# Will this change to a Trainium2 kernel pass its check?

The kernel runs 3 model parts in a row (bertl, olmo1, exaone) on the 8 cores of one Trainium2 chip. It is written with Tile and Bass and kept as a source tree under src/, which a build step joins into one file. The check builds it, runs it in the instruction-level simulator with the race detector on, and compares the outputs with a reference. The source before the change passes.

## The change

~~~diff
--- a/src/bertl/attention.py
+++ b/src/bertl/attention.py
@@ -1,6 +1,6 @@
 from src.bertl import plan
 from src.bertl.config import BV
-from src.common.banks import half_words, hold, turn, work
+from src.common.banks import half_words, hold, keep_warm, turn, work
 from src.common.kit import ACT, ALU, X
 UNITS = 12
 AHEAD = 3
@@ -20,6 +20,7 @@
             j, h = head_rows(i)
             t = i % 3
             k.pe.wait_ge(k.free[b], r)
+            keep_warm(k, b, 1)
             k.pe.matmul(k.bank[b][:, :384], k.t["q"][h, j, t * 128 : t * 128 + 128], k.t["k"][h, j, :], start=True, stop=True).then_inc(k.ready[b])
         u = i - AHEAD
         if 0 <= u < UNITS:
--- a/src/bertl/ffn.py
+++ b/src/bertl/ffn.py
@@ -1,16 +1,18 @@
 from src.bertl import plan
 from src.bertl.config import BD, BU, TOK
-from src.common.banks import hold, work
+from src.common.banks import hold, keep_warm, work
 from src.common.kit import ACT, ALU
 from src.common.stream import fetched, rows_view, slot
 def up(k):
-    k.pe.wait_ge(k.sem("b_h1"), 8)
     for q in range(8):
         w = rows_view(slot(k, plan.N_UP + q), 8, 512)
         fetched(k, k.pe, plan.N_UP + q)
         for a in range(2):
             b, r = work(plan.W_UP + 2 * q + a)
             k.pe.wait_ge(k.free[b], r)
+            if q + a == 0:
+                keep_warm(k, b, 10)
+                k.pe.wait_ge(k.sem("b_h1"), 8)
             for z in range(2):
                 i = 2 * a + z
                 for m in range(8):
--- a/src/bertl/norm_a.py
+++ b/src/bertl/norm_a.py
@@ -5,7 +5,7 @@
 def run(k):
     x1, root, vec = k.t["x1"], k.t["rstd"], k.t["b_vec"]
     norms.center(k, x1[:], x1[:], 8, TOK, plan.L_NORM_A)
-    norms.deviation(k, x1[:], k.t["sq"][:], root, k.t["ones_h"][:, 0, :], k.t["eps"][:, EPS : EPS + 1], 8, TOK, plan.L_NORM_A + 1, 0)
+    norms.deviation(k, x1[:], k.t["sq"][:], root, k.t["ones_h"][:, 0, :], k.t["eps"][:, EPS : EPS + 1], 8, TOK, plan.L_NORM_A + 1, 0, warm=6)
     k.dve.wait_ge(k.sem("rooted"), 1)
     k.dve.tensor_tensor(x1[:], x1[:], over_tiles(root[:, 1, :], 8), ALU.mult).then_inc(k.sem("b_normed"))
     k.act.wait_ge(k.sem("b_normed"), 1)
--- a/src/bertl/norm_m.py
+++ b/src/bertl/norm_m.py
@@ -2,9 +2,10 @@
 from src.bertl.config import BM, EPS, GM, TOK
 from src.common import norms
 from src.common.banks import emptied, hold
-from src.common.kit import ACT, ALU, over_tiles
+from src.common.kit import ACT, ALU, EXP_LN, over_tiles
 def run(k):
     y, root, vec = k.t["y"], k.t["rstd"], k.t["b_vec"]
+    k.act.preload_act_table_set(EXP_LN)
     for m in range(8):
         k.pe.wait_ge(*(emptied(k, hold, plan.L_DOWN + m // 4) if m % 4 == 3 else (k.sem("b_y"), m - m // 4 + 1)))
         norms.mean_tile(k, y, k.t["ones_f"][:], 8, m, TOK, plan.L_NORM_M)
--- a/src/bertl/oproj.py
+++ b/src/bertl/oproj.py
@@ -1,7 +1,7 @@
 from src.bertl import plan
 from src.bertl.config import BO, TOK
 from src.common import norms
-from src.common.banks import emptied, hold, work
+from src.common.banks import emptied, hold, keep_warm, work
 from src.common.exchange import ARRIVED, scatter
 from src.common.kit import ALU
 from src.common.stream import fetched, rows_view, slot
@@ -14,10 +14,12 @@
     mixr = k.t["mixr"][:].rearrange("p (b g) (j c) -> p b g j c", b=2, j=2)
     for i in range(2):
         fetched(k, k.pe, plan.N_O + i)
-    k.pe.wait_ge(k.sem("r_b_mix"), ARRIVED)
     for m in range(8):
         b, r = work(plan.W_OUT + m)
         k.pe.wait_ge(k.free[b], r)
+        if m == 0:
+            keep_warm(k, b, 10)
+            k.pe.wait_ge(k.sem("r_b_mix"), ARRIVED)
         for kk in range(8):
             w = rows_view(slot(k, plan.N_O + kk // 4), 4, 1024)
             mm = k.pe.matmul(k.bank[b][:, :TOK], w[:, kk % 4, m * 128 : m * 128 + 128], mixr[:, :, kk // 2, kk % 2, :], start=kk == 0, stop=kk == 7)
--- a/src/bertl/turn_x.py
+++ b/src/bertl/turn_x.py
@@ -1,11 +1,13 @@
 from src.bertl import plan
-from src.common.banks import emptied, filled, half_words, turn
+from src.common.banks import emptied, filled, half_words, keep_warm, turn
 def block_positions(k):
-    k.pe.wait_ge(k.sem("tab_done"), 1)
+    k.pe.wait_ge(k.sem("tab_done"), 2)
     for t in range(3):
         b, r = turn(plan.T_X + t)
+        k.pe.wait_ge(k.free[b], r)
+        if t == 0:
+            keep_warm(k, b, 6)
         k.pe.wait_ge(k.sem(f"b_x_in{t}"), 16)
-        k.pe.wait_ge(k.free[b], r)
         out = half_words(k, b)
         for m in range(8):
             last = k.pe.transpose(out[:, m * 128 : m * 128 + 128], k.t["xb"][:, t, m * 128 : m * 128 + 128], k.tab["ident"])
--- a/src/common/arena.py
+++ b/src/common/arena.py
@@ -22,7 +22,6 @@
     "mean64": (10528, [128, 128], F32),
     "hid3": (11040, [128, 4, 16], BF),
     "one_col": (11168, [128, 1], F32),
-    "unused": (11200, [128, 1], F32),
 }
 BERTL = {
     "tab_f": (0, [128, 612], F32),
--- a/src/common/banks.py
+++ b/src/common/banks.py
@@ -13,6 +13,9 @@
     k.free = [k.sem(f"free{b}") for b in range(8)]
 def half_words(k, b):
     return k.bank[b].bitcast(BF)
+def keep_warm(k, b, n):
+    for _ in range(n):
+        k.pe.matmul(k.bank[b], k.tab["ident"], k.t["tab"][:, :512], start=True, stop=True)
 def filled(k, ring, u):
     b, r = ring(u)
     return k.ready[b], r + 1
--- a/src/common/constants.py
+++ b/src/common/constants.py
@@ -1,16 +1,17 @@
 from src.common.banks import half_words, turn
-from src.common.kit import ACT
+from src.common.kit import EXP_LN
 from src.common.tables import CAST, CAST_COLS
 EPS = (1e-5, 1e-6)
 def fetch(k):
     table = k.nc.inline_tensor(CAST)
-    k.act.dma_start(out=k.t["tab_f"][:], in_=table[:, :]).then_inc(k.sem("tab_in"), 16)
+    k.act.dma_start(out=k.t["tab_f"][:, :128], in_=table[:, :128]).then_inc(k.sem("ident_in"), 16)
+    k.act.dma_start(out=k.t["tab_f"][:, 128:], in_=table[:, 128:]).then_inc(k.sem("tab_in"), 16)
 def make(k):
+    k.dve.wait_ge(k.sem("ident_in"), 16)
+    k.dve.tensor_copy(k.t["tab"][:, :128], k.t["tab_f"][:, :128]).then_inc(k.sem("tab_done"))
     k.dve.wait_ge(k.sem("tab_in"), 16)
-    k.dve.tensor_copy(k.t["tab"][:], k.t["tab_f"][:]).then_inc(k.sem("tab_done"))
-    k.dve.memset(k.t["unused"][:], 1.0).then_inc(k.sem("tab_done"))
-    k.act.wait_ge(k.sem("tab_done"), 2)
-    k.act.activation(k.t["unused"][:], k.t["unused"][:], ACT.Ln)
+    k.dve.tensor_copy(k.t["tab"][:, 128:], k.t["tab_f"][:, 128:]).then_inc(k.sem("tab_done"))
+    k.act.preload_act_table_set(EXP_LN)
     k.dve.memset(k.t["ones_g"][:], 1 / 2048)
     k.dve.memset(k.t["one_row"][:], 1.0)
     k.dve.memset(k.t["one_col"][:], 1.0)
--- a/src/common/kit.py
+++ b/src/common/kit.py
@@ -3,6 +3,7 @@
 ACT, ALU, X = mybir.ActivationFunctionType, mybir.AluOpType, mybir.AxisListType.X
 GROUPS = [list(range(8))]
 CORES = 8
+EXP_LN = "natural_log_exp_and_others"
 class Kit:
     def __init__(self, tc, ins, outs):
         self.tc, self.nc, self.ins, self.outs = tc, tc.nc, ins, outs
--- a/src/common/norms.py
+++ b/src/common/norms.py
@@ -1,4 +1,4 @@
-from src.common.banks import emptied, filled, hold
+from src.common.banks import emptied, filled, hold, keep_warm
 from src.common.kit import ACT, ALU, over_tiles
 def mean_tile(k, x, ones, n, m, tok, u):
     b, r = hold(u)
@@ -11,12 +11,13 @@
     b, r = hold(u)
     k.dve.wait_ge(*filled(k, hold, u))
     k.dve.tensor_tensor(out, x, over_tiles(k.bank[b][:, :tok], n), ALU.subtract).then_inc(k.free[b])
-def deviation(k, x, sq, root, ones, eps, n, tok, u, nth):
+def deviation(k, x, sq, root, ones, eps, n, tok, u, nth, warm=0):
     k.act.wait_ge(*emptied(k, hold, u - 1))
     k.act.activation(sq, x, ACT.Square).then_inc(k.sem("squared"))
     b, r = hold(u)
     ps = k.bank[b][:, :tok]
     k.pe.wait_ge(k.free[b], r)
+    keep_warm(k, b, warm)
     k.pe.wait_ge(k.sem("squared"), nth + 1)
     for m in range(n):
         mm = k.pe.matmul(ps, ones, sq[:, m, :], start=m == 0, stop=m == n - 1)
--- a/src/exaone/final.py
+++ b/src/exaone/final.py
@@ -1,15 +1,15 @@
 from src.common.banks import emptied, half_words, turn
 from src.common.kit import ALU
 from src.exaone.config import GM
-from src.exaone.project_out import summed
+from src.exaone.project_out import normed
 from src.tail import base
 def run(k):
-    summed(k, "fin", k.t["d3e"], "r_e_d", GM, 1)
+    normed(k, "fin", GM, 1)
     k.dve.wait_ge(k.sem("e_x31"), 2)
     k.dve.tensor_tensor(k.t["y2"][:], k.t["t3"][:], k.t["x31"][:], ALU.add).then_inc(k.sem("e_y2"))
     k.pe.wait_ge(k.sem("e_y2"), 1)
     for z in range(2):
-        u = base("fin", ring=1) + z
+        u = base("fin_norm", ring=1) + z
         b, r = turn(u)
         k.pe.wait_ge(k.free[b], r)
         for m in range(8):
@@ -21,6 +21,6 @@
         copy = k.act.copy(out, src) if z == 0 else k.dve.tensor_copy(out, src)
         copy.then_inc(k.free[b])
     for z in range(2):
-        k.pool.wait_ge(*emptied(k, turn, base("fin", ring=1) + z))
+        k.pool.wait_ge(*emptied(k, turn, base("fin_norm", ring=1) + z))
     k.pool.sem_inc(k.sem("y2_done"), 1)
 
--- a/src/exaone/keys.py
+++ b/src/exaone/keys.py
@@ -2,7 +2,7 @@
 from src.common.stream import fetched, slot
 from src.olmo1 import plan as before
 def run(k, j):
-    z, u = j // 4, before.T_KEYS + j
+    z, u = j // 4, (before.T_KEYS, before.T_KEYS_2)[j // 4] + j % 4
     b, r = turn(u)
     s = slot(k, before.N_KEYS + z).rearrange("p (b a d) -> p b a d", b=8, a=8)
     out = half_words(k, b)
--- a/src/exaone/loads.py
+++ b/src/exaone/loads.py
@@ -13,7 +13,7 @@
         out.append(Load([(v[:, :4], src[:, :4]), (v[:, 4:], src[:, 4:])], release[z]))
     return out
 def keys(k):
-    return cache(k, before.N_KEYS, tensors(k)["k_past"], [filled(k, turn, before.T_KEYS + 4 * z + 3) for z in range(2)])
+    return cache(k, before.N_KEYS, tensors(k)["k_past"], [filled(k, turn, u + 3) for u in (before.T_KEYS, before.T_KEYS_2)])
 def weight_loads(k):
     w = tensors(k)
     out = [block(k, plan.N_Q, w["w_q"], 16, 256, None)]
--- a/src/exaone/project_out.py
+++ b/src/exaone/project_out.py
@@ -4,7 +4,7 @@
 from src.common.kit import ACT, ALU, X, over_tiles, over_tokens
 from src.common.stream import fetched, rows_view, slot
 from src.exaone import plan
-from src.exaone.config import EPS
+from src.exaone.config import EPS, GA
 from src.exaone.query import rows_in
 from src.tail import base
 def part(k, step, x, tiles, n, out, every, arrival):
@@ -28,10 +28,10 @@
 def ffn_part(k):
     k.pe.wait_ge(*emptied(k, work, base("gu3")))
     part(k, "d3", k.t["hid3"], 4, plan.N_DOWN, k.t["d3m"], k.t["d3e"], "r_e_d")
-def summed(k, step, every, arrival, gain, nth):
+def summed(k, step, every, arrival, nth):
     u = base(step)
     b, r = work(u)
-    y, t3, root = k.bank[b][:, :256], k.t["t3"], k.t["root3"]
+    y = k.bank[b][:, :256]
     k.pe.wait_ge(k.sem(arrival), ARRIVED)
     k.pe.wait_ge(k.free[b], r)
     for s in range(8):
@@ -41,18 +41,27 @@
     k.act.activation(k.t["sq3"][:].rearrange("p m b -> p (m b)"), y, ACT.Square).then_inc(k.sem("e_rms"))
     k.dve.wait_ge(k.sem("e_rms"), 2 * nth + 1)
     k.dve.tensor_reduce(k.t["part3"][:], k.t["sq3"][:].rearrange("p m b -> p b m"), X, ALU.add).then_inc(k.sem("e_rms"))
-    b2, r2 = work(u + 1)
+def normed(k, step, gain, nth):
+    u = base(step)
+    b, r = work(u)
+    y, t3, root = k.bank[b][:, :256], k.t["t3"], k.t["root3"]
+    u2 = base(step + "_norm")
+    b2, r2 = work(u2)
     k.pe.wait_ge(k.sem("e_rms"), 2 * nth + 2)
     k.pe.wait_ge(k.free[b2], r2)
     k.pe.matmul(k.bank[b2][:, :16], k.t["ones_g"][:], k.t["part3"][:], start=True, stop=True).then_inc(k.ready[b2])
-    rsqrt(k, k.bank[b2][:, :16], root[:, 0, :16], root[:, 1, :16], k.t["eps"][:, EPS : EPS + 1], filled(k, work, u + 1), k.free[b2], emptied(k, work, u + 1), k.sem("e_root"))
+    rsqrt(k, k.bank[b2][:, :16], root[:, 0, :16], root[:, 1, :16], k.t["eps"][:, EPS : EPS + 1], filled(k, work, u2), k.free[b2], emptied(k, work, u2), k.sem("e_root"))
     k.dve.wait_ge(k.sem("e_root"), nth + 2)
     k.dve.tensor_tensor(t3[:], y.rearrange("p (m b) -> p m b", m=16), over_tiles(root[:, 1, :16], 16), ALU.mult).then_inc(k.free[b])
     k.dve.wait_ge(*emptied(k, work, u))
     k.dve.tensor_tensor(t3[:], t3[:], over_tokens(k.t["e_vec"][:, gain : gain + 16], 16), ALU.mult).then_inc(k.sem("e_t3"))
     k.dve.wait_ge(k.sem("e_t3"), nth + 1)
+def sum_attention(k):
+    summed(k, "x31", k.t["o3e"], "r_e_o", 0)
+def sum_ffn(k):
+    summed(k, "fin", k.t["d3e"], "r_e_d", 1)
 def after_attention(k):
-    summed(k, "x31", k.t["o3e"], "r_e_o", 0, 0)
+    normed(k, "x31", GA, 0)
     k.dve.tensor_tensor(k.t["x31b"][:], k.t["t3"][:], rows_in(k), ALU.add).then_inc(k.sem("e_x31"))
     k.dve.tensor_tensor(k.t["x31"][:], k.t["t3"][:], rows_in(k), ALU.add).then_inc(k.sem("e_x31"))
 
--- a/src/olmo1/down.py
+++ b/src/olmo1/down.py
@@ -8,7 +8,7 @@
     b, r = work(base("down", t, n))
     if n == 0:
         for i in range(4, 8):
-            k.pe.wait_ge(*emptied(k, work, base("gu", t // 2, i)))
+            k.pe.wait_ge(*emptied(k, work, base("gate", t // 2, i)))
     k.pe.wait_ge(k.free[b], r)
     for kk in range(8):
         if n == 0 and kk % 2 == 0:
--- a/src/olmo1/gate_up.py
+++ b/src/olmo1/gate_up.py
@@ -1,27 +1,33 @@
-from src.common.banks import emptied, work
+from src.common.banks import emptied, keep_warm, work
 from src.common.exchange import ARRIVED
 from src.common.kit import ACT, ALU
 from src.common.stream import fetched, rows_view, slot
 from src.olmo1 import plan
 from src.tail import base
-def start(k, half):
-    k.pe.wait_ge(k.sem(f"r_o_h{half}"), ARRIVED)
-def tile(k, half, i):
+def gate(k, half, i):
+    b, r = work(base("gate", half, i))
+    k.pe.wait_ge(k.free[b], r)
+    if i == 0:
+        if half == 0:
+            keep_warm(k, b, 8)
+        k.pe.wait_ge(k.sem(f"r_o_h{half}"), ARRIVED)
+    project(k, half, i, 0, k.bank[b])
+def project(k, half, i, z, ps):
     x = k.t["ht"][:, half].rearrange("p s m (t c) -> p m t s c", t=2)
-    b, r = work(base("gu", half, i))
+    n = plan.N_GU + i // 2 * 2 + z
+    fetched(k, k.pe, n)
+    w = rows_view(slot(k, n), 16, 256)
+    for m in range(16):
+        mm = k.pe.matmul(ps[:, z * 256 : z * 256 + 256], w[:, m, i % 2 * 128 : i % 2 * 128 + 128], x[:, m], start=m == 0, stop=m == 15)
+    return mm
+def up(k, half, i):
+    b, r = work(base("gate", half, i))
     ps = k.bank[b]
-    k.pe.wait_ge(k.free[b], r)
-    for z in range(2):
-        n = plan.N_GU + i // 2 * 2 + z
-        fetched(k, k.pe, n)
-        w = rows_view(slot(k, n), 16, 256)
-        for m in range(16):
-            mm = k.pe.matmul(ps[:, z * 256 : z * 256 + 256], w[:, m, i % 2 * 128 : i % 2 * 128 + 128], x[:, m], start=m == 0, stop=m == 15)
-    mm.then_inc(k.ready[b])
+    project(k, half, i, 1, ps).then_inc(k.ready[b])
     n = half * 8 + i
     k.act.wait_ge(k.ready[b], r + 1)
     if n >= 2:
-        k.act.wait_ge(*emptied(k, work, base("gu", (n - 2) // 8, (n - 2) % 8)))
+        k.act.wait_ge(*emptied(k, work, base("gate", (n - 2) // 8, (n - 2) % 8)))
     k.act.activation(k.t["gate"][:, n % 2, :], ps[:, :256], ACT.Silu).then_inc(k.sem("o_gate"))
     k.dve.wait_ge(k.sem("o_gate"), n + 1)
     k.dve.tensor_tensor(k.t["hid2"][:, i, :], k.t["gate"][:, n % 2, :], ps[:, 256:], ALU.mult).then_inc(k.free[b])
--- a/src/olmo1/loads.py
+++ b/src/olmo1/loads.py
@@ -12,7 +12,7 @@
         out.append(block(k, plan.N_O + i, w["w_o"][i * 256 : i * 256 + 256, :], 2, 2048, filled(k, work, plan.W_OUT + 7)))
     for q in range(4):
         for z, n in enumerate(("w_gate", "w_up")):
-            out.append(block(k, plan.N_GU + 2 * q + z, w[n][:, q * 256 : q * 256 + 256], 16, 256, filled(k, work, base("gu", 1, 2 * q + 1))))
+            out.append(block(k, plan.N_GU + 2 * q + z, w[n][:, q * 256 : q * 256 + 256], 16, 256, filled(k, work, base("gate", 1, 2 * q + 1))))
     for i in range(4):
         out.append(block(k, plan.N_DOWN + i, w["w_down"][i * 256 : i * 256 + 256, :], 2, 2048, filled(k, work, base("down", 3, 3))))
     return out
--- a/src/olmo1/norm_m.py
+++ b/src/olmo1/norm_m.py
@@ -4,19 +4,21 @@
 from src.common.kit import ALU, over_tiles, over_tokens
 from src.olmo1 import plan
 from src.olmo1.config import EPS, GM
-def run(k, half):
-    x, c, root = k.t["x2"][:, :, half * 32 : half * 32 + 32], k.t["c2"][:, half], k.t["root2"]
-    u = plan.L_NORM_M + 2 * half
-    for m in range(16):
-        if m % 4 == 0:
-            k.pe.wait_ge(*emptied(k, work, plan.W_OUT + 4 * half + m // 4))
+def mean(k, half, g):
+    x, u = k.t["x2"][:, :, half * 32 : half * 32 + 32], plan.L_NORM_M + 2 * half
+    k.pe.wait_ge(*emptied(k, work, plan.W_OUT + 4 * half + g))
+    for m in range(4 * g, 4 * g + 4):
         norms.mean_tile(k, x, k.t["ones_g"][:], 16, m, 32, u)
-    norms.center(k, x, c, 16, 32, u)
+    if g == 3:
+        norms.center(k, x, k.t["c2"][:, half], 16, 32, u)
+def scale(k, half):
+    c, root, u = k.t["c2"][:, half], k.t["root2"], plan.L_NORM_M + 2 * half
     norms.deviation(k, c, k.t["sq2"][:, half], root, k.t["ones_h"][:, 1, :], k.t["eps"][:, EPS : EPS + 1], 16, 32, u + 1, plan.NTH + 1 + half)
+    k.dve.wait_ge(k.sem("squared"), plan.NTH + 2 + half)
+    k.dve.tensor_tensor(c, c, over_tokens(k.t["o_vec"][:, GM : GM + 16], 32), ALU.mult).then_inc(k.sem("o_normed"))
     k.dve.wait_ge(k.sem("rooted"), plan.NTH + 2 + half)
-    k.dve.tensor_tensor(c, c, over_tiles(root[:, 1, :32], 16), ALU.mult).then_inc(k.sem("o_normed"))
     k.dve.wait_ge(k.sem("o_normed"), half + 1)
-    k.dve.tensor_tensor(k.t["hb"][:, half], c, over_tokens(k.t["o_vec"][:, GM : GM + 16], 32), ALU.mult).then_inc(k.sem("o_hb"))
+    k.dve.tensor_tensor(k.t["hb"][:, half], c, over_tiles(root[:, 1, :32], 16), ALU.mult).then_inc(k.sem("o_hb"))
     k.pool.wait_ge(k.sem("o_hb"), half + 1)
     gather(k, k.t["ht"][:, half].rearrange("p s m c -> p s (m c)"), k.t["hb"][:, half].rearrange("p m c -> p (m c)"), f"r_o_h{half}", "R p f -> S p R f")
 
--- a/src/olmo1/oproj.py
+++ b/src/olmo1/oproj.py
@@ -1,26 +1,27 @@
-from src.common.banks import work
+from src.common.banks import keep_warm, work
 from src.common.exchange import ARRIVED
 from src.common.kit import ALU
 from src.common.stream import fetched, rows_view, slot
 from src.olmo1 import plan
-def run(k, half):
+def run(k, half, g):
     mixr = k.t["mixr2"][:, half].rearrange("p s (j c) -> p s j c", j=2)
-    if half == 0:
-        for i in range(8):
-            fetched(k, k.pe, plan.N_O + i)
-    k.pe.wait_ge(k.sem(f"r_o_mix{half}"), ARRIVED)
-    for g in range(4):
-        b, r = work(plan.W_OUT + 4 * half + g)
-        k.pe.wait_ge(k.free[b], r)
-        for a in range(4):
-            m = 4 * g + a
-            for kk in range(16):
-                w = rows_view(slot(k, plan.N_O + kk // 2), 2, 2048)
-                mm = k.pe.matmul(k.bank[b][:, a * 32 : a * 32 + 32], w[:, kk % 2, m * 128 : m * 128 + 128], mixr[:, kk // 2, kk % 2, :], start=kk == 0, stop=kk == 15)
-        mm.then_inc(k.ready[b])
-        k.dve.wait_ge(k.ready[b], r + 1)
-        own = slice(32 + half * 32, 64 + half * 32)
-        ps = k.bank[b][:, :128].rearrange("p (m c) -> p m c", m=4)
-        res = k.t["y0"][:, g % 2 * 4 : g % 2 * 4 + 4, own]
-        k.dve.tensor_tensor(k.t["x2"][:, 4 * g : 4 * g + 4, half * 32 : half * 32 + 32], ps, res, ALU.add).then_inc(k.free[b])
+    b, r = work(plan.W_OUT + 4 * half + g)
+    k.pe.wait_ge(k.free[b], r)
+    if g == 0:
+        if half == 0:
+            keep_warm(k, b, 8)
+            for i in range(8):
+                fetched(k, k.pe, plan.N_O + i)
+        k.pe.wait_ge(k.sem(f"r_o_mix{half}"), ARRIVED)
+    for a in range(4):
+        m = 4 * g + a
+        for kk in range(16):
+            w = rows_view(slot(k, plan.N_O + kk // 2), 2, 2048)
+            mm = k.pe.matmul(k.bank[b][:, a * 32 : a * 32 + 32], w[:, kk % 2, m * 128 : m * 128 + 128], mixr[:, kk // 2, kk % 2, :], start=kk == 0, stop=kk == 15)
+    mm.then_inc(k.ready[b])
+    k.dve.wait_ge(k.ready[b], r + 1)
+    own = slice(32 + half * 32, 64 + half * 32)
+    ps = k.bank[b][:, :128].rearrange("p (m c) -> p m c", m=4)
+    res = k.t["y0"][:, g % 2 * 4 : g % 2 * 4 + 4, own]
+    k.dve.tensor_tensor(k.t["x2"][:, 4 * g : 4 * g + 4, half * 32 : half * 32 + 32], ps, res, ALU.add).then_inc(k.free[b])
 
--- a/src/olmo1/plan.py
+++ b/src/olmo1/plan.py
@@ -7,8 +7,9 @@
 T_VEC = before.T_NEXT
 T_TRIG = T_VEC + 1
 T_KEYS = before.T_END
-T_ATT = T_KEYS + 8
-T_END = T_ATT + 8
+T_ATT = T_KEYS + 4
+T_KEYS_2 = T_ATT + 8
+T_END = T_KEYS_2 + 4
 L_NORM = before.L_END
 L_MIX = L_NORM + 2
 L_NORM_M = L_MIX + 4
--- a/src/olmo1/qkv.py
+++ b/src/olmo1/qkv.py
@@ -1,4 +1,4 @@
-from src.common.banks import emptied, filled, turn, work
+from src.common.banks import emptied, filled, keep_warm, turn, work
 from src.common.exchange import ARRIVED
 from src.common.kit import ACT, ALU
 from src.common.stream import rows_view, slot
@@ -8,8 +8,11 @@
 PAIRS = "q0 k0 q1 k1".split()
 def run(k):
     nat = k.t["nt"][:].rearrange("p s m (t c) -> p m t s c", t=4)
+    b, r = work(AT["q0"])
+    k.pe.wait_ge(k.sem("o_folded"), 24)
+    k.pe.wait_ge(k.free[b], r)
+    keep_warm(k, b, 6)
     k.pe.wait_ge(k.sem("r_o_n"), ARRIVED)
-    k.pe.wait_ge(k.sem("o_folded"), 24)
     k.dve.wait_ge(k.sem("r_o_n"), ARRIVED)
     k.dve.wait_ge(*emptied(k, turn, plan.T_TRIG))
     for name in plan.QKV_ORDER:
--- a/src/schedule.py
+++ b/src/schedule.py
@@ -61,6 +61,7 @@
 def body(k, pid):
     constants.fetch(k)
     constants.fetch_rows(k, k.act, k.t["b_raw"], [b_tensors(k)[n] for n in B_VECTORS], "b_vec_in")
+    k.pool.wait_ge(k.sem("full1"), 32)
     constants.fetch_rows(k, k.pool, k.t["o_raw"], [o_tensors(k)[n] for n in ("g_a", "g_m")], "o_vec_in")
     o_loads.fetch_small(k)
     e_loads.fetch_small(k)
@@ -101,21 +102,30 @@
 def olmo1(k):
     o_handoff.run(k)
     b_rows.run(k)
-    for j in range(8):
+    for j in range(4):
         e_keys.run(k, j)
     o_qkv.run(k)
     o_attention.run(k)
-    for half in range(2):
-        o_oproj.run(k, half)
-        o_norm_m.run(k, half)
-def gate_up(k, half, i):
-    if i == 0:
-        o_gate_up.start(k, half)
-    o_gate_up.tile(k, half, i)
-STEPS = {"gu": gate_up, "down": o_down.run, "red": o_reduce.run, "rows": o_reduce.rows}
+    for j in range(4, 8):
+        e_keys.run(k, j)
+    for g in range(4):
+        o_oproj.run(k, 0, g)
+        if g:
+            o_norm_m.mean(k, 0, g - 1)
+    o_norm_m.mean(k, 0, 3)
+    for g in range(4):
+        o_oproj.run(k, 1, g)
+        if g == 1:
+            o_norm_m.scale(k, 0)
+        if g:
+            o_norm_m.mean(k, 1, g - 1)
+    o_norm_m.mean(k, 1, 3)
+    o_norm_m.scale(k, 1)
+STEPS = {"gate": o_gate_up.gate, "up": o_gate_up.up, "down": o_down.run, "red": o_reduce.run, "rows": o_reduce.rows}
 STEPS |= {"hand_over": e_query.hand_over, "project": e_query.project, "head_norm": e_query.head_norm, "rotate": e_query.rotate}
 STEPS |= {"score": e_softmax.score, "weights": e_softmax.weights, "mix3": e_values.mix, "mixed": e_values.mixed}
-STEPS |= {"o3": e_out.attention_part, "x31": e_out.after_attention, "gu3": e_ffn.run, "d3": e_out.ffn_part, "fin": e_final.run}
+STEPS |= {"o3": e_out.attention_part, "x31": e_out.sum_attention, "x31_norm": e_out.after_attention, "gu3": e_ffn.run}
+STEPS |= {"d3": e_out.ffn_part, "fin": e_out.sum_ffn, "fin_norm": e_final.run}
 def end(k):
     k.pool.wait_ge(k.sem("sent"), 16 * 9)
     k.pool.wait_ge(k.sem("credits_out"), 32)
--- a/src/tail.py
+++ b/src/tail.py
@@ -1,13 +1,13 @@
 from src.olmo1 import plan
-GATES = [("gu", 1, i) for i in range(8)]
-DOWNS = [[("down", t, n) for n in range(4)] for t in range(4)]
-ORDER = [("gu", 0, i) for i in range(8)] + DOWNS[0] + DOWNS[1][:2] + [("red", 0), ("hand_over",)] + DOWNS[1][2:] + [("rows", 0), GATES[0]]
-ORDER += [("project",), GATES[1], ("head_norm",), ("red", 1), ("rotate",), ("rows", 1), GATES[2], ("score",), GATES[3], ("weights",), GATES[4], ("mix3",), GATES[5]]
-ORDER += [("mixed",), ("o3",), GATES[6], GATES[7], ("x31",)] + DOWNS[2] + [("gu3",), DOWNS[3][0], ("d3",), DOWNS[3][1], ("red", 2), DOWNS[3][2], ("rows", 2), DOWNS[3][3]]
-ORDER += [("fin",), ("red", 3), ("rows", 3)]
-USES = {"gu": (1, 0, 0), "down": (1, 0, 0), "red": (1, 0, 0), "rows": (0, 2, 0), "hand_over": (0, 0, 0), "project": (2, 0, 0), "head_norm": (1, 0, 0)}
-USES |= {"rotate": (1, 0, 0), "score": (1, 0, 2), "weights": (0, 1, 0), "mix3": (1, 0, 2), "mixed": (1, 0, 0), "o3": (1, 0, 0), "x31": (2, 0, 0)}
-USES |= {"gu3": (1, 0, 0), "d3": (1, 0, 0), "fin": (2, 2, 0)}
+G = [[(z, 1, i) for z in ("gate", "up")] for i in range(8)]
+D = [[("down", t, n) for n in range(4)] for t in range(4)]
+ORDER = [(z, 0, i) for i in range(8) for z in ("gate", "up")] + D[0] + D[1][:2] + [("red", 0), ("hand_over",)] + D[1][2:] + [("rows", 0), *G[0]]
+ORDER += [("project",), G[1][0], ("head_norm",), G[1][1], ("rotate",), G[2][0], ("score",), G[2][1], ("red", 1), G[3][0], ("weights",), G[3][1], ("mix3",)]
+ORDER += [*G[4], ("rows", 1), ("mixed",), ("o3",), *G[5], G[6][0], ("x31",), G[6][1], ("x31_norm",), G[7][0], ("gu3",), G[7][1], ("d3",), *D[2]]
+ORDER += [("fin",), D[3][0], ("fin_norm",), D[3][1], ("red", 2), D[3][2], ("rows", 2), D[3][3], ("red", 3), ("rows", 3)]
+USES = {"gate": (1, 0, 0), "up": (0, 0, 0), "down": (1, 0, 0), "red": (1, 0, 0), "rows": (0, 2, 0), "hand_over": (0, 0, 0), "project": (2, 0, 0)}
+USES |= {"head_norm": (1, 0, 0), "rotate": (1, 0, 0), "score": (1, 0, 2), "weights": (0, 1, 0), "mix3": (1, 0, 2), "mixed": (1, 0, 0), "o3": (1, 0, 0)}
+USES |= {"x31": (1, 0, 0), "x31_norm": (1, 0, 0), "gu3": (1, 0, 0), "d3": (1, 0, 0), "fin": (1, 0, 0), "fin_norm": (1, 2, 0)}
 BASE = {}
 _at = (plan.W_END, plan.T_END, plan.L_END)
 for _step in ORDER:
~~~

## Review

The change moves PSUM turns, adds warm-up matmuls and splits steps of the tail. In what order are the steps emitted in src/schedule.py?

~~~text
$ cat -n src/schedule.py | sed -n '48,125p'
48	    done = {(k.sem("r_y0"), AT_RANK0): [k.dram["y0"][:, :]], (k.sem("y0_own"), 16): [k.dram["y0"][:, :]], (k.sem("y2_done"), 1): [k.t["y2_rows"][:]]}
49	    for t in range(4):
50	        done[k.sem(f"r_y1_{t}"), AT_RANK0] = [rows[t][:]]
51	    rest = [t[:] for n, t in k.t.items() if n != "y2_rows"]
52	    with tc.tile_critical(name="layers", done=done | {(k.sem("end"), 1): rest + [k.psum[:]]}):
53	        body(k, pid)
54	    for arm in tc.SwitchCoreId([mybir.EngineType.SP], n=128):
55	        if arm.logical % CORES == 0:
56	            nc.sync.dma_start(out=outs[0][:, :], in_=k.dram["y0"][:, :])
57	            for t in range(4):
58	                if t == 3:
59	                    nc.sync.dma_start(out=outs[2][:, :], in_=k.t["y2_rows"][:])
60	                nc.sync.dma_start(out=outs[1][t * 128 : t * 128 + 128, :], in_=rows[t][:])
61	def body(k, pid):
62	    constants.fetch(k)
63	    constants.fetch_rows(k, k.act, k.t["b_raw"], [b_tensors(k)[n] for n in B_VECTORS], "b_vec_in")
64	    constants.fetch_rows(k, k.pool, k.t["o_raw"], [o_tensors(k)[n] for n in ("g_a", "g_m")], "o_vec_in")
65	    o_loads.fetch_small(k)
66	    e_loads.fetch_small(k)
67	    loads = b_loads.weight_loads(k) + o_loads.weight_loads(k, e_loads.keys(k)) + e_loads.weight_loads(k)
68	    stream_loads(k, loads, pid)
69	    bertl(k)
70	    olmo1(k)
71	    for step in ORDER:
72	        STEPS[step[0]](k, *step[1:])
73	    end(k)
74	def stream_loads(k, loads, pid):
75	    b_loads.fetch_block_rows(k, pid)
76	    stream.issue(k, loads, 0, 2)
77	    b_loads.fetch_own_rows(k, pid)
78	    stream.issue(k, loads, 2, 12)
79	    k.sp.wait_ge(k.sem("r_b_mix"), 16)
80	    stream.issue(k, loads, 12, 26)
81	    k.sp.wait_ge(k.sem("r_o_n"), 16)
82	    stream.issue(k, loads, 26, len(loads))
83	def bertl(k):
84	    constants.make(k)
85	    b_turn_x.block_positions(k)
86	    b_qkv.project_qk(k)
87	    constants.to_columns(k, k.t["b_raw"], k.t["b_vec"], 86, "b_vec_in", 160, b_plan.T_VEC)
88	    b_qkv.project_v(k)
89	    b_qkv.copy_out(k)
90	    b_turn_x.own_positions(k)
91	    b_attention.run(k)
92	    b_oproj.exchange(k)
93	    constants.to_columns(k, k.t["o_raw"], k.t["o_vec"], 32, "o_vec_in", 32, o_plan.T_VEC)
94	    o_trig.run(k)
95	    e_setup.run(k)
96	    b_oproj.run(k)
97	    b_norm_a.run(k)
98	    b_ffn.up(k)
99	    b_ffn.down(k, beside=o_fold.run)
100	    b_norm_m.run(k)
101	def olmo1(k):
102	    o_handoff.run(k)
103	    b_rows.run(k)
104	    for j in range(8):
105	        e_keys.run(k, j)
106	    o_qkv.run(k)
107	    o_attention.run(k)
108	    for half in range(2):
109	        o_oproj.run(k, half)
110	        o_norm_m.run(k, half)
111	def gate_up(k, half, i):
112	    if i == 0:
113	        o_gate_up.start(k, half)
114	    o_gate_up.tile(k, half, i)
115	STEPS = {"gu": gate_up, "down": o_down.run, "red": o_reduce.run, "rows": o_reduce.rows}
116	STEPS |= {"hand_over": e_query.hand_over, "project": e_query.project, "head_norm": e_query.head_norm, "rotate": e_query.rotate}
117	STEPS |= {"score": e_softmax.score, "weights": e_softmax.weights, "mix3": e_values.mix, "mixed": e_values.mixed}
118	STEPS |= {"o3": e_out.attention_part, "x31": e_out.after_attention, "gu3": e_ffn.run, "d3": e_out.ffn_part, "fin": e_final.run}
119	def end(k):
120	    k.pool.wait_ge(k.sem("sent"), 16 * 9)
121	    k.pool.wait_ge(k.sem("credits_out"), 32)
122	    for t in range(4):
123	        k.pool.wait_ge(k.sem(f"o_sent{t}"), 16)
124	    rows_sent(k, 5)
125	    k.pool.sem_inc(k.sem("end"), 1)
~~~

How do work, turn and hold in src/common/banks.py map a use to a bank and a free count, and what do filled and emptied wait on?

~~~text
$ cat -n src/common/banks.py | sed -n '1,21p'
1	from src.common.kit import BF, F32
2	WORK, TURN, HOLD = (0, 1, 2, 3), (4, 5), (6, 7)
3	def work(u):
4	    return WORK[u % 4], u // 4
5	def turn(u):
6	    return TURN[u % 2], u // 2
7	def hold(u):
8	    return HOLD[u % 2], u // 2
9	def place(k):
10	    k.psum = k.nc.alloc_psum_tensor("psum", [128, 4096], F32)
11	    k.bank = [k.psum[:, b * 512 : b * 512 + 512] for b in range(8)]
12	    k.ready = [k.sem(f"ready{b}") for b in range(8)]
13	    k.free = [k.sem(f"free{b}") for b in range(8)]
14	def half_words(k, b):
15	    return k.bank[b].bitcast(BF)
16	def filled(k, ring, u):
17	    b, r = ring(u)
18	    return k.ready[b], r + 1
19	def emptied(k, ring, u):
20	    b, r = ring(u)
21	    return k.free[b], r + 1
~~~

src/common/banks.py gives bank = ring[u mod n] and free count u div n. The ring functions show that a use's count is only right when uses on a bank are emitted in rising order. How does src/tail.py turn ORDER and USES into those numbers?

~~~text
$ cat -n src/tail.py | sed -n '1,17p'
1	from src.olmo1 import plan
2	GATES = [("gu", 1, i) for i in range(8)]
3	DOWNS = [[("down", t, n) for n in range(4)] for t in range(4)]
4	ORDER = [("gu", 0, i) for i in range(8)] + DOWNS[0] + DOWNS[1][:2] + [("red", 0), ("hand_over",)] + DOWNS[1][2:] + [("rows", 0), GATES[0]]
5	ORDER += [("project",), GATES[1], ("head_norm",), ("red", 1), ("rotate",), ("rows", 1), GATES[2], ("score",), GATES[3], ("weights",), GATES[4], ("mix3",), GATES[5]]
6	ORDER += [("mixed",), ("o3",), GATES[6], GATES[7], ("x31",)] + DOWNS[2] + [("gu3",), DOWNS[3][0], ("d3",), DOWNS[3][1], ("red", 2), DOWNS[3][2], ("rows", 2), DOWNS[3][3]]
7	ORDER += [("fin",), ("red", 3), ("rows", 3)]
8	USES = {"gu": (1, 0, 0), "down": (1, 0, 0), "red": (1, 0, 0), "rows": (0, 2, 0), "hand_over": (0, 0, 0), "project": (2, 0, 0), "head_norm": (1, 0, 0)}
9	USES |= {"rotate": (1, 0, 0), "score": (1, 0, 2), "weights": (0, 1, 0), "mix3": (1, 0, 2), "mixed": (1, 0, 0), "o3": (1, 0, 0), "x31": (2, 0, 0)}
10	USES |= {"gu3": (1, 0, 0), "d3": (1, 0, 0), "fin": (2, 2, 0)}
11	BASE = {}
12	_at = (plan.W_END, plan.T_END, plan.L_END)
13	for _step in ORDER:
14	    BASE[_step] = _at
15	    _at = tuple(x + y for x, y in zip(_at, USES[_step[0]]))
16	def base(*step, ring=0):
17	    return BASE[step][ring]
~~~

Lines 103 to 110 of schedule.py issue projections and norms of OLMO1 in the old order. What numbers do the turns, holds and loads get in src/olmo1/plan.py?

~~~text
$ cat -n src/olmo1/plan.py | sed -n '1,22p'
1	from src.bertl import plan as before
2	W_QKV = before.W_END
3	QKV_ORDER = "q0 k0 rq0 q1 rk0 k1 rq1 v0 rk1 v1 v2 v3".split()
4	W_ATT = W_QKV + len(QKV_ORDER)
5	W_OUT = W_ATT + 8
6	W_END = W_OUT + 8
7	T_VEC = before.T_NEXT
8	T_TRIG = T_VEC + 1
9	T_KEYS = before.T_END
10	T_ATT = T_KEYS + 8
11	T_END = T_ATT + 8
12	L_NORM = before.L_END
13	L_MIX = L_NORM + 2
14	L_NORM_M = L_MIX + 4
15	L_END = L_NORM_M + 4
16	N_QKV = before.N_END
17	N_KEYS = N_QKV + 3
18	N_O = N_KEYS + 2
19	N_GU = N_O + 8
20	N_DOWN = N_GU + 8
21	N_END = N_DOWN + 4
22	NTH = 2
~~~

The change lets pool wait on full1 at 32 before schedule.py line 64. Who increments full1 and by how much, and how does src/common/stream.py use it?

~~~text
$ cat -n src/common/stream.py | sed -n '1,20p'
1	from src.common.arena import SLOTS
2	class Load:
3	    def __init__(self, pieces, release):
4	        self.pieces, self.release = pieces, release
5	def slot(k, n):
6	    return k.t[f"slot{n % SLOTS}"]
7	def fetched(k, engine, n):
8	    engine.wait_ge(k.sem(f"full{n % SLOTS}"), 32 * (n // SLOTS + 1))
9	def rows_view(s, rows, cols):
10	    return s[:, : rows * cols].rearrange("p (m n) -> p m n", m=rows)
11	def block(k, n, source, rows, cols, release):
12	    v, src = rows_view(slot(k, n), rows, cols), source.rearrange("(m p) n -> p m n", p=128)
13	    half = rows // 2
14	    return Load([(v[:, :half], src[:, :half]), (v[:, half:], src[:, half:])], release)
15	def issue(k, loads, first, last):
16	    for n in range(first, last):
17	        if n >= SLOTS:
18	            k.sp.wait_ge(*loads[n - SLOTS].release)
19	        for view, src in loads[n].pieces:
20	            k.sp.dma_start(out=view, in_=src).then_inc(k.sem(f"full{n % SLOTS}"), 16)
~~~

The hazards to check are warm matmuls overwriting banks, ring counts after the reorder, full1 at 32, tab_done at 2, and table loads. Which activations and tab_done waits on ACT does src/ hold?

~~~text
$ grep -rnE 'ACT\.|act\.(copy|activation|mul|add)|tab_done|full1|"tab_in"|act_table' src
src/olmo1/down.py:24:    copy = k.act.copy(dst, k.bank[b]) if n % 2 == 0 else k.dve.tensor_copy(dst, k.bank[b])
src/olmo1/reduce.py:31:        copy = k.act.copy(out, src) if z == 0 else k.dve.tensor_copy(out, src)
src/olmo1/fold.py:13:            k.act.activation(w[:, 8 + m, :], w[:, 8 + m, :], ACT.Copy, scale=g[:, GA + 8 + m : GA + 9 + m]).then_inc(k.sem("o_scaled"))
src/olmo1/attention.py:36:    k.act.activation(k.t["p2"][:, u % 4, :n], ps[:, :n], ACT.Exp, bias=stat[:, 0, u : u + 1], accum_out=stat[:, 1, u : u + 1]).then_inc(k.free[b])
src/olmo1/attention.py:57:    copy = k.act.copy(dst, src) if j == 0 else k.dve.tensor_copy(dst, src)
src/olmo1/attention.py:73:    k.act.copy(k.t["mix2"][:, half, :, j].rearrange("p s t c -> p t s c"), src).then_inc(k.free[b])
src/olmo1/qkv.py:46:    k.act.activation(dst, k.bank[b][:], ACT.Copy, scale=SCALE if pair[0] == "q" else 1.0).then_inc(k.free[b])
src/olmo1/qkv.py:57:    k.act.copy(k.t["v2"][:, t, :], k.bank[b][:, :256]).then_inc(k.free[b])
src/olmo1/gate_up.py:25:    k.act.activation(k.t["gate"][:, n % 2, :], ps[:, :256], ACT.Silu).then_inc(k.sem("o_gate"))
src/bertl/norm_m.py:22:            k.act.activation(k.t["y0"][:, m, :], y[:, m, :], ACT.Identity, bias=b, scale=g).then_inc(k.sem("b_y0"))
src/bertl/norm_a.py:19:            k.act.activation(k.t["h1"][:, m, :], x1[:, m, :], ACT.Identity, bias=b, scale=g).then_inc(k.sem("b_h1"))
src/bertl/turn_x.py:4:    k.pe.wait_ge(k.sem("tab_done"), 1)
src/bertl/turn_x.py:19:            k.act.copy(dst, src).then_inc(k.free[b])
src/bertl/attention.py:52:    copy = k.dve.tensor_copy(dst, src) if engine is k.dve else k.act.copy(dst, src)
src/bertl/attention.py:81:            k.act.activation(k.t["p"][:, i % 4, :], k.bank[b][:, :384], ACT.Exp, bias=stat[:, 0, i : i + 1], accum_out=stat[:, 1, i : i + 1]).then_inc(k.free[b])
src/bertl/attention.py:91:    k.act.activation(k.t["mix"][:, :, j].rearrange("p s t c -> p t s c"), src, ACT.Identity, bias=k.t["b_vec"][:, BV + j : BV + j + 1]).then_inc(k.free[b])
src/bertl/ffn.py:22:                op = k.act.activation(k.t["hid"][:, i, :], k.bank[b][:, z * TOK : z * TOK + TOK], ACT.Gelu_apprx_tanh, bias=k.t["b_vec"][:, BU + i : BU + i + 1])
src/bertl/qkv.py:33:    k.dve.tensor_scalar(k.t["scaled_bq"][:], vec[:, BQ : BQ + 2], 0.125, None, ALU.mult).then_inc(k.sem("tab_done"))
src/bertl/qkv.py:34:    k.act.wait_ge(k.sem("tab_done"), 7)
src/bertl/qkv.py:40:        k.act.activation(k.t["qk"[u // 2]][:, j, :], k.bank[b][:, :384], ACT.Identity, bias=bias, scale=scale).then_inc(k.free[b])
src/common/constants.py:7:    k.act.dma_start(out=k.t["tab_f"][:], in_=table[:, :]).then_inc(k.sem("tab_in"), 16)
src/common/constants.py:9:    k.dve.wait_ge(k.sem("tab_in"), 16)
src/common/constants.py:10:    k.dve.tensor_copy(k.t["tab"][:], k.t["tab_f"][:]).then_inc(k.sem("tab_done"))
src/common/constants.py:11:    k.dve.memset(k.t["unused"][:], 1.0).then_inc(k.sem("tab_done"))
src/common/constants.py:12:    k.act.wait_ge(k.sem("tab_done"), 2)
src/common/constants.py:13:    k.act.activation(k.t["unused"][:], k.t["unused"][:], ACT.Ln)
src/common/constants.py:17:    k.dve.memset(k.t["ones_f"][:], 1 / 1024).then_inc(k.sem("tab_done"))
src/common/constants.py:20:        k.dve.memset(k.t["eps"][:, i : i + 1], EPS[i]).then_inc(k.sem("tab_done"))
src/common/constants.py:21:    k.dve.memset(k.t["scaled_bq"][:], 0.0).then_inc(k.sem("tab_done"))
src/common/norms.py:16:    k.act.activation(sq, x, ACT.Square).then_inc(k.sem("squared"))
src/common/norms.py:27:    k.act.activation(log, ps, ACT.Ln, bias=eps).then_inc(free)
src/common/norms.py:29:    k.act.activation(out, log, ACT.Exp, scale=-0.5).then_inc(done)
src/exaone/query.py:42:    k.act.copy(k.t["vn"][:], k.bank[b][:16, :64]).then_inc(k.free[b])
src/exaone/query.py:47:    k.act.activation(k.t["qf_sq"][:], qf, ACT.Square).then_inc(k.sem("e_sq"))
src/exaone/final.py:21:        copy = k.act.copy(out, src) if z == 0 else k.dve.tensor_copy(out, src)
src/exaone/project_out.py:22:    k.act.copy(out[:], k.bank[b][:, :256]).then_inc(k.free[b])
src/exaone/project_out.py:41:    k.act.activation(k.t["sq3"][:].rearrange("p m b -> p (m b)"), y, ACT.Square).then_inc(k.sem("e_rms"))
src/exaone/ffn.py:22:    k.act.activation(k.t["gate3"][:], ps[:, 0], ACT.Silu).then_inc(k.sem("e_gate"))
src/exaone/softmax.py:31:        k.act.activation(k.t["p3"][:, z * 512 : z * 512 + 512], k.bank[b][:64, :], ACT.Exp, bias=col(k, BIAS), scale=SCALE, accum_out=col(k, SUM0 + z)).then_inc(k.free[b])
src/exaone/softmax.py:32:    k.act.activation(col(k, NEW), k.bank[new][:64, :1], ACT.Exp, bias=col(k, BIAS), scale=SCALE).then_inc(k.free[new])
(41 lines in all)
~~~

Those lines put all tab_done increments on DVE, with ACT waiting for 7 in bertl/qkv.py line 34. Norm halves are now interleaved, and norms.py lines 16, 27 and 29 were printed without their waits. On which hold bank and counts do mean_tile, center, deviation and rsqrt wait?

~~~text
$ cat -n src/common/norms.py | sed -n '1,29p'
1	from src.common.banks import emptied, filled, hold
2	from src.common.kit import ACT, ALU, over_tiles
3	def mean_tile(k, x, ones, n, m, tok, u):
4	    b, r = hold(u)
5	    if m == 0:
6	        k.pe.wait_ge(k.free[b], r)
7	    mm = k.pe.matmul(k.bank[b][:, :tok], ones, x[:, m, :], start=m == 0, stop=m == n - 1)
8	    if m == n - 1:
9	        mm.then_inc(k.ready[b])
10	def center(k, x, out, n, tok, u):
11	    b, r = hold(u)
12	    k.dve.wait_ge(*filled(k, hold, u))
13	    k.dve.tensor_tensor(out, x, over_tiles(k.bank[b][:, :tok], n), ALU.subtract).then_inc(k.free[b])
14	def deviation(k, x, sq, root, ones, eps, n, tok, u, nth):
15	    k.act.wait_ge(*emptied(k, hold, u - 1))
16	    k.act.activation(sq, x, ACT.Square).then_inc(k.sem("squared"))
17	    b, r = hold(u)
18	    ps = k.bank[b][:, :tok]
19	    k.pe.wait_ge(k.free[b], r)
20	    k.pe.wait_ge(k.sem("squared"), nth + 1)
21	    for m in range(n):
22	        mm = k.pe.matmul(ps, ones, sq[:, m, :], start=m == 0, stop=m == n - 1)
23	    mm.then_inc(k.ready[b])
24	    rsqrt(k, ps, root[:, 0, :tok], root[:, 1, :tok], eps, filled(k, hold, u), k.free[b], emptied(k, hold, u), k.sem("rooted"))
25	def rsqrt(k, ps, log, out, eps, ready, free, freed, done):
26	    k.act.wait_ge(*ready)
27	    k.act.activation(log, ps, ACT.Ln, bias=eps).then_inc(free)
28	    k.act.wait_ge(*freed)
29	    k.act.activation(out, log, ACT.Exp, scale=-0.5).then_inc(done)
~~~

The tail moves red 1 and rows 1 behind later steps, as the printed src/tail.py lines and the change show. What do src/olmo1/reduce.py lines wait on for recv, part and rows, and what credits do they return?

~~~text
$ cat -n src/olmo1/reduce.py | sed -n '1,34p'
1	from src.common.banks import emptied, filled, half_words, turn, work
2	from src.common.exchange import ARRIVED, give_credit, to_rank0
3	from src.common.kit import ALU
4	from src.tail import base
5	def run(k, t):
6	    b, r = work(base("red", t))
7	    k.pe.wait_ge(k.sem(f"r_o_part{t}"), ARRIVED)
8	    k.pe.wait_ge(k.free[b], r)
9	    for m in range(16):
10	        mm = k.pe.matmul(k.bank[b][:, m * 16 : m * 16 + 16], k.t["recv"][:, t % 2, m * 128 : m * 128 + 128], k.tab["sum16"], start=True, stop=True)
11	    mm.then_inc(k.ready[b])
12	    k.dve.wait_ge(k.ready[b], r + 1)
13	    ps = k.bank[b][:, :256].rearrange("p (m c) -> p m c", m=16)
14	    k.dve.tensor_tensor(k.t["y1t"][:, t], ps, k.t["x2"][:, :, t * 16 : t * 16 + 16], ALU.add).then_inc(k.free[b])
15	    if t < 2:
16	        k.pool.wait_ge(*filled(k, work, base("red", t)))
17	        give_credit(k, f"r_o_credit{t}")
18	def rows(k, t):
19	    k.pe.wait_ge(*emptied(k, work, base("red", t)))
20	    dst = k.t[f"rows{t}"][:16, :]
21	    for z in range(2):
22	        u = base("rows", t, ring=1) + z
23	        b, r = turn(u)
24	        k.pe.wait_ge(k.free[b], r)
25	        for m in range(8):
26	            last = k.pe.transpose(half_words(k, b)[:16, m * 128 : m * 128 + 128], k.t["y1t"][:, t, 8 * z + m, :], k.tab["ident"])
27	        last.then_inc(k.ready[b])
28	        engine = (k.act, k.dve)[z]
29	        engine.wait_ge(*filled(k, turn, u))
30	        out, src = dst[:, z * 1024 : z * 1024 + 1024], half_words(k, b)[:16, :]
31	        copy = k.act.copy(out, src) if z == 0 else k.dve.tensor_copy(out, src)
32	        copy.then_inc(k.free[b])
33	        k.pool.wait_ge(*emptied(k, turn, u))
34	    to_rank0(k, lambda rank: k.t[f"rows{t}"][16 * rank : 16 * rank + 16, :], dst, f"r_y1_{t}")
~~~

The steps score and weights now stand between halves of gate tiles, score before red 1 and weights after it. What do src/exaone/softmax.py lines wait on, and when do they give their banks back?

~~~text
$ cat -n src/exaone/softmax.py | sed -n '1,47p'
1	from src.common.banks import emptied, filled, half_words, hold, turn, work
2	from src.common.kit import ACT, ALU, X
3	from src.exaone.config import SCALE
4	from src.tail import base
5	MAX, BIAS, SUM0, SUM1, NEW, TOTAL, INV = range(7)
6	def col(k, c):
7	    return k.t["stat3"][:, c : c + 1]
8	def score(k):
9	    u = base("score", ring=2)
10	    k.pe.wait_ge(k.sem("e_qp"), 2)
11	    b, r = work(base("score"))
12	    k.pe.wait_ge(k.free[b], r)
13	    k.pe.matmul(k.bank[b][:64, :1], k.t["prod"][:].rearrange("p h b -> p (h b)"), k.t["one_col"][:64, :], start=True, stop=True).then_inc(k.ready[b])
14	    for z in range(2):
15	        b, r = hold(u + z)
16	        k.pe.wait_ge(k.free[b], r)
17	        for j in range(8):
18	            mm = k.pe.matmul(k.bank[b][:64, :], k.t["qp"][:, j].rearrange("p h b -> p (h b)"), k.t["kt"][:, j, z * 512 : z * 512 + 512], start=j == 0, stop=j == 7)
19	        mm.then_inc(k.ready[b])
20	    new, rn = work(base("score"))
21	    both = k.psum[:64, hold(u)[0] * 512 : hold(u)[0] * 512 + 1024]
22	    for z in range(2):
23	        k.dve.wait_ge(*filled(k, hold, u + z))
24	    k.dve.tensor_reduce(col(k, MAX), both, X, ALU.max).then_inc(k.sem("e_soft"))
25	    k.dve.wait_ge(k.sem("e_soft"), 1)
26	    k.dve.wait_ge(k.ready[new], rn + 1)
27	    k.dve.tensor_scalar(col(k, BIAS), col(k, MAX), k.bank[new][:64, :1], -SCALE, ALU.max, ALU.mult).then_inc(k.sem("e_soft"))
28	    k.act.wait_ge(k.sem("e_soft"), 2)
29	    for z in range(2):
30	        b, r = hold(u + z)
31	        k.act.activation(k.t["p3"][:, z * 512 : z * 512 + 512], k.bank[b][:64, :], ACT.Exp, bias=col(k, BIAS), scale=SCALE, accum_out=col(k, SUM0 + z)).then_inc(k.free[b])
32	    k.act.activation(col(k, NEW), k.bank[new][:64, :1], ACT.Exp, bias=col(k, BIAS), scale=SCALE).then_inc(k.free[new])
33	    k.dve.wait_ge(*emptied(k, work, base("score")))
34	    k.dve.tensor_scalar(col(k, TOTAL), col(k, SUM0), col(k, SUM1), col(k, NEW), ALU.add, ALU.add).then_inc(k.sem("e_soft"))
35	    k.dve.wait_ge(k.sem("e_soft"), 3)
36	    k.dve.reciprocal(col(k, INV), col(k, TOTAL)).then_inc(k.sem("e_soft"))
37	def weights(k):
38	    b, r = turn(base("weights", ring=1))
39	    u = base("score", ring=2)
40	    for z in range(2):
41	        k.pe.wait_ge(*emptied(k, hold, u + z))
42	    k.pe.wait_ge(k.free[b], r)
43	    for a in range(8):
44	        last = k.pe.transpose(half_words(k, b)[:, a * 64 : a * 64 + 64], k.t["p3"][:, a * 128 : a * 128 + 128], k.tab["ident"][:64, :64])
45	    last.then_inc(k.ready[b])
46	    k.dve.wait_ge(k.ready[b], r + 1)
47	    k.dve.tensor_copy(k.t["pt3"][:], half_words(k, b)[:, :512].rearrange("p (a c) -> p a c", a=8)).then_inc(k.free[b])
~~~

Slot releases of later loads hang on gate tiles: which load numbers does src/exaone/plan.py give to v, o and the FFN?

~~~text
$ cat -n src/exaone/plan.py | sed -n '1,12p'
1	from src.bertl import plan as early
2	from src.olmo1 import plan as before
3	T_VEC = early.T_NEXT + 2
4	W_TRIG = early.W_NEXT
5	N_Q = before.N_END
6	N_KV = N_Q + 1
7	N_V = N_KV + 1
8	N_O = N_V + 2
9	N_GU = N_O + 1
10	N_DOWN = N_GU + 4
11	N_END = N_DOWN + 2
12	SENT = 16 * 6
~~~

A load n waits on SP for the release of load n minus 15, as stream.py lines 17 and 18 showed. In which order does src/exaone/loads.py list its loads, and on which engine go its small loads?

~~~text
$ cat -n src/exaone/loads.py | sed -n '1,41p'
1	from src.common.banks import filled, turn
2	from src.common.constants import fetch_rows
3	from src.common.stream import Load, block, slot
4	from src.common.tables import KEPT
5	from src.exaone import plan
6	from src.exaone.config import tensors
7	from src.olmo1 import plan as before
8	def cache(k, n, past, release):
9	    out = []
10	    for z in range(2):
11	        v = slot(k, n + z).rearrange("p (b a d) -> p b a d", b=8, a=8)
12	        src = past[z * 8 : z * 8 + 8, 0].rearrange("b (p a) d -> p b a d", a=8)
13	        out.append(Load([(v[:, :4], src[:, :4]), (v[:, 4:], src[:, 4:])], release[z]))
14	    return out
15	def keys(k):
16	    return cache(k, before.N_KEYS, tensors(k)["k_past"], [filled(k, turn, before.T_KEYS + 4 * z + 3) for z in range(2)])
17	def weight_loads(k):
18	    w = tensors(k)
19	    out = [block(k, plan.N_Q, w["w_q"], 16, 256, None)]
20	    kv = slot(k, plan.N_KV)[:, :2048].rearrange("p (z m n) -> p z m n", z=2, m=16)
21	    out.append(Load([(kv[:, z], w[n].rearrange("(m p) n -> p m n", p=128)) for z, n in enumerate(("w_k", "w_v"))], None))
22	    out += cache(k, plan.N_V, w["v_past"], (None, None))
23	    out.append(block(k, plan.N_O, w["w_o"], 2, 2048, None))
24	    for q in range(2):
25	        for z, n in enumerate(("w_gate", "w_up")):
26	            out.append(block(k, plan.N_GU + 2 * q + z, w[n][:, q * 256 : q * 256 + 256], 16, 256, None))
27	    for i in range(2):
28	        out.append(block(k, plan.N_DOWN + i, w["w_down"][i * 256 : i * 256 + 256, :], 2, 2048, None))
29	    return out
30	def fetch_small(k):
31	    w, small = tensors(k), k.sem("e_small_in")
32	    table = k.nc.inline_tensor(KEPT)
33	    k.pool.dma_start(out=k.t["mean64"][:], in_=table[:, :128]).then_inc(small, 16)
34	    k.pool.dma_start(out=k.t["dup"][:], in_=table[:, 128:].rearrange("p (a w c) -> p a w c", a=2, w=3)).then_inc(small, 16)
35	    for z, n in enumerate(("cos", "sin")):
36	        k.pool.dma_start(out=k.t["cs_raw"][0:1, z, :], in_=w[n][0:1, :]).then_inc(small, 16)
37	    for z, n in enumerate(("g_qn", "g_kn")):
38	        for a in range(2):
39	            k.pool.dma_start(out=k.t["gain_raw"][z : z + 1, a, :], in_=w[n].rearrange("(o d) -> o d", o=1)).then_inc(small, 16)
40	    fetch_rows(k, k.pool, k.t["e_raw"], [w["g_a2"], w["g_m2"]], "e_small_in")
41	SMALL = 16 * 10
~~~

score in softmax.py waits for e_qp and for the free counts of its work and hold banks and then reads kt, with no wait for the key turns in lines 9 to 19. Which engines copy the key turns into kt in src/exaone/keys.py?

~~~text
$ cat -n src/exaone/keys.py | sed -n '1,19p'
1	from src.common.banks import half_words, turn
2	from src.common.stream import fetched, slot
3	from src.olmo1 import plan as before
4	def run(k, j):
5	    z, u = j // 4, before.T_KEYS + j
6	    b, r = turn(u)
7	    s = slot(k, before.N_KEYS + z).rearrange("p (b a d) -> p b a d", b=8, a=8)
8	    out = half_words(k, b)
9	    fetched(k, k.pe, before.N_KEYS + z)
10	    k.pe.wait_ge(k.free[b], r)
11	    for half in range(2):
12	        for a in range(8):
13	            last = k.pe.transpose(out[half * 64 : half * 64 + 64, a * 128 : a * 128 + 128], s[:, j % 4 * 2 + half, a, :], k.tab["ident"])
14	    last.then_inc(k.ready[b])
15	    engine = (k.act, k.dve)[j % 2]
16	    engine.wait_ge(k.ready[b], r + 1)
17	    dst = k.t["kt"][:, j, :]
18	    copy = k.act.copy(dst, out) if j % 2 == 0 else k.dve.tensor_copy(dst, out)
19	    copy.then_inc(k.free[b])
~~~

The member lists of the table set were not read.

## Verdict

1. The change adds warm matmuls, splits gate/up and sum/norm, interleaves oproj with norms, and moves keys 4-7 and the tail steps.
2. Warm matmuls overwrite a bank only after its free wait. PE first waits tab_done 2, both copies on DVE; the total before scaled_bq stays 6, so ACT's 7 holds.
3. Ring order: turns run keys 4, attention 8, keys 4. No bank is reused between gate and up, or between a sum and its norm: at most two other work uses intervene.
4. Score does not wait for kt, but rows 0 (reduce.py line 24) takes both turn banks after the keys are freed, before score on PE.
5. In scale, the in-place gain waits for squared NTH+2+half, the Square's own count. root2 is rewritten by ACT after center(1), which follows scale(0) on DVE. mean(1,0) waits for center(0)'s free.
6. The heaviest risk is a slot deadlock: o N_GU+15 = e N_Q+3. Hence V+1 and O need up(1,1); gu3's last load, N_Q+8, needs up(1,5); d3's N_Q+10 needs up(1,7). Each precedes its reader. N_GU+6 needs keys 7, emitted before gates.
7. red 1's credit precedes D[3]; full1 reaches 32 by load 1 without a wait.
8. Open: table set members and detector rules were not read; likely harmless.

Forecast: passes.

## The check

~~~text
tile_stack_bertl_olmo1_exaone.py: 47 modules, 1713 lines
Relative error of output 0 in the simulator: 2.944e-03
Relative error of output 1 in the simulator: 5.683e-03
Relative error of output 2 in the simulator: 8.760e-03
1 passed
~~~

## What the pass rests on

The check passed, with the largest relative error 8.760e-03 on output 2. In scale the gain is now applied in place to c2, which ACT's Square also reads. How do the current norm_m.py lines order the two, and which bank names are imported?

~~~text
$ cat -n src/olmo1/norm_m.py | sed -n '1,24p'
1	from src.common import norms
2	from src.common.banks import emptied, work
3	from src.common.exchange import gather
4	from src.common.kit import ALU, over_tiles, over_tokens
5	from src.olmo1 import plan
6	from src.olmo1.config import EPS, GM
7	def mean(k, half, g):
8	    x, u = k.t["x2"][:, :, half * 32 : half * 32 + 32], plan.L_NORM_M + 2 * half
9	    k.pe.wait_ge(*emptied(k, work, plan.W_OUT + 4 * half + g))
10	    for m in range(4 * g, 4 * g + 4):
11	        norms.mean_tile(k, x, k.t["ones_g"][:], 16, m, 32, u)
12	    if g == 3:
13	        norms.center(k, x, k.t["c2"][:, half], 16, 32, u)
14	def scale(k, half):
15	    c, root, u = k.t["c2"][:, half], k.t["root2"], plan.L_NORM_M + 2 * half
16	    norms.deviation(k, c, k.t["sq2"][:, half], root, k.t["ones_h"][:, 1, :], k.t["eps"][:, EPS : EPS + 1], 16, 32, u + 1, plan.NTH + 1 + half)
17	    k.dve.wait_ge(k.sem("squared"), plan.NTH + 2 + half)
18	    k.dve.tensor_tensor(c, c, over_tokens(k.t["o_vec"][:, GM : GM + 16], 32), ALU.mult).then_inc(k.sem("o_normed"))
19	    k.dve.wait_ge(k.sem("rooted"), plan.NTH + 2 + half)
20	    k.dve.wait_ge(k.sem("o_normed"), half + 1)
21	    k.dve.tensor_tensor(k.t["hb"][:, half], c, over_tiles(root[:, 1, :32], 16), ALU.mult).then_inc(k.sem("o_hb"))
22	    k.pool.wait_ge(k.sem("o_hb"), half + 1)
23	    gather(k, k.t["ht"][:, half].rearrange("p s m c -> p s (m c)"), k.t["hb"][:, half].rearrange("p m c -> p (m c)"), f"r_o_h{half}", "R p f -> S p R f")
~~~

Lines 16 to 18 of norm_m.py show that ACT's Square reads c and DVE then overwrites c, with line 17 between them; the imports hold emptied and work. If line 17 waits just for center's own free count, does the check see a race on c2?

Line 17 of src/olmo1/norm_m.py makes DVE wait for squared at NTH+2+half, the increment of the ACT Square that reads c2, before line 18 multiplies c2 by the gain in place. The patch makes DVE wait for the free count of center instead. That keeps center's write ordered before the multiplication, but Square waits for the same count, so nothing orders its read against the overwrite. The race detector should stop the run; without it, the variance could include the gain and give wrong values.

~~~diff
--- a/src/olmo1/norm_m.py
+++ b/src/olmo1/norm_m.py
@@ -1,5 +1,5 @@
 from src.common import norms
-from src.common.banks import emptied, work
+from src.common.banks import emptied, hold, work
 from src.common.exchange import gather
 from src.common.kit import ALU, over_tiles, over_tokens
 from src.olmo1 import plan
@@ -14,7 +14,7 @@
 def scale(k, half):
     c, root, u = k.t["c2"][:, half], k.t["root2"], plan.L_NORM_M + 2 * half
     norms.deviation(k, c, k.t["sq2"][:, half], root, k.t["ones_h"][:, 1, :], k.t["eps"][:, EPS : EPS + 1], 16, 32, u + 1, plan.NTH + 1 + half)
-    k.dve.wait_ge(k.sem("squared"), plan.NTH + 2 + half)
+    k.dve.wait_ge(*emptied(k, hold, u))
     k.dve.tensor_tensor(c, c, over_tokens(k.t["o_vec"][:, GM : GM + 16], 32), ALU.mult).then_inc(k.sem("o_normed"))
     k.dve.wait_ge(k.sem("rooted"), plan.NTH + 2 + half)
     k.dve.wait_ge(k.sem("o_normed"), half + 1)
~~~

Data race: the build should succeed and the simulator should stop with a RaceCondition on c2 in olmo1/norm_m.py, between ACT's Square reading c2 (norms.py line 16) and DVE's in-place multiplication at line 18.

~~~text
tile_stack_bertl_olmo1_exaone.py: 47 modules, 1713 lines
E   concourse.bass_interp.WorkerRaceCondition: Worker process crashed during simulation: 1 (exit code 1), 2 (exit code 1), 3 (exit code 1), 4 (exit code 1), 5 (exit code 1), 6 (exit code 1), 7 (exit code 1), 8 (exit code 1)
E   Worker 1 raised bass_rust.RaceCondition: Single-core race (core 0)
E   WRITE(timed_kernel/c2_152) without proper synchronization with prior op READ(timed_kernel/c2_152) which is Activation instruction #140, but this WRITE is only synchronized with Activation instructions through #138.
E   Prior Instruction I-3129 : ACT Activation wait:S[free6]>=8 out=[dt.bfloat16@timed_kernel/sq2_153_set:[[1024, 128], [1, 512]]] in=[dt.float32@timed_kernel/c2_152_set:[[1024, 128], [1, 512]], 0, 1, 0] func=ActivationFunctionType.Square  update:S[squared]++1 layer=timed_kernel
E   Current Instruction I-3153 : DVE TensorTensor wait:S[free6]>=8 out=[dt.float32@timed_kernel/c2_152_set:[[1024, 128], [1, 512]]] in=[dt.float32@timed_kernel/c2_152_set:[[1024, 128], [1, 512]], dt.float32@timed_kernel/o_vec_104_set+16:[[32, 128], [1, 16], [0, 32]]] op=AluOpType.mult  update:S[o_normed]++1 layer=timed_kernel
E   Prior READ AP: PhysicalAccessPattern(ap=[[1024, 128], [1, 512]], offset=0, dtype=dt.float32, dynamic_ap_info=None, memref='timed_kernel/c2_152', memsetref='timed_kernel/c2_152_set', shape_register=None, bass_ap=None)
E   Current WRITE AP: PhysicalAccessPattern(ap=[[1024, 128], [1, 512]], offset=0, dtype=dt.float32, dynamic_ap_info=None, memref='timed_kernel/c2_152', memsetref='timed_kernel/c2_152_set', shape_register=None, bass_ap=None)
E   Shadow view of prior READ:1617
E   Shadow view of current WRITE:1617
E   Prior Instruction Traceback:
E     File "test_sim_stack_bertl_olmo1_exaone.py", line 1161, in test_tile_stack_bertl_olmo1_exaone
E       _rtest()
E     File "test_sim_stack_bertl_olmo1_exaone.py", line 867, in test_tile_stack_bertl_olmo1_exaone
E       _ret = tile_stack_bertl_olmo1_exaone_kernel(tc, ins, outs)
E     File "src/main.py:6, in tile_stack_bertl_olmo1_exaone_kernel
E       schedule__run(tc, ins, outs)
E     File "src/schedule.py:53, in schedule__run
E       schedule__body(k, pid)
E     File "src/schedule.py:71, in schedule__body
E       schedule__olmo1(k)
E     File "src/schedule.py:119, in schedule__olmo1
E       olmo1_norm_m__scale(k, 0)
E     File "src/olmo1/norm_m.py:16, in olmo1_norm_m__scale
E       common_norms__deviation(k, c, k.t["sq2"][:, half], root, k.t["ones_h"][:, 1, :], k.t["eps"][:, olmo1_config__EPS : olmo1_config__EPS + 1], 16, 32, u + 1, olmo1_plan__NTH + 1 + half)
E     File "src/common/norms.py:16, in common_norms__deviation
E       k.act.activation(sq, x, common_kit__ACT.Square).then_inc(k.sem("squared"))
E   Current Instruction Traceback:
E     File "test_sim_stack_bertl_olmo1_exaone.py", line 1161, in test_tile_stack_bertl_olmo1_exaone
E       _rtest()
E     File "test_sim_stack_bertl_olmo1_exaone.py", line 867, in test_tile_stack_bertl_olmo1_exaone
E       _ret = tile_stack_bertl_olmo1_exaone_kernel(tc, ins, outs)
E     File "src/main.py:6, in tile_stack_bertl_olmo1_exaone_kernel
E       schedule__run(tc, ins, outs)
E     File "src/schedule.py:53, in schedule__run
E       schedule__body(k, pid)
E     File "src/schedule.py:71, in schedule__body
E       schedule__olmo1(k)
E     File "src/schedule.py:119, in schedule__olmo1
E       olmo1_norm_m__scale(k, 0)
E     File "src/olmo1/norm_m.py:18, in olmo1_norm_m__scale
E       k.dve.tensor_tensor(c, c, common_kit__over_tokens(k.t["o_vec"][:, olmo1_config__GM : olmo1_config__GM + 16], 32), common_kit__ALU.mult).then_inc(k.sem("o_normed"))
E   caused by RuntimeError: in instruction I-3153: OpDebugInfo(OpDebugInfoData { op_name: None, tensorizer_id: None, filename: Some("tile_stack_bertl_olmo1_exaone.py"), lineno: Some(1488), bass_funcname: Some("olmo1_norm_m__scale"), kernel_name: Some("test_tile_stack_bertl_olmo1_exaone:timed_kernel"), 
E   (The other workers' errors are in this exception's `raised`, and on stderr.)
1 failed
~~~

## Why

In `scale` of src/olmo1/norm_m.py, DVE now multiplies c2 by the gain in place, and ACT's Square in src/common/norms.py reads the same c2. The passing version puts a DVE wait on squared, at Square's own count, between the two. With that wait replaced by one on center's free count, the run ended in RaceCondition: DVE's write to c2 against ACT's Square read, both instructions waiting on free6 at 8. This isolates that one wait; the passing run does not isolate the ring counts, the warm matmuls, the slot releases or the reordered tail. In these runs, the overwrite of c2 held where DVE's wait was met only after Square had finished (rooted before the change, squared after it), and raced where DVE and Square waited for the same earlier count.

Read before the verdict: src/schedule.py:48-125, src/common/banks.py:1-21, src/tail.py:1-17, src/olmo1/plan.py:1-22, src/common/stream.py:1-20, src/common/norms.py:1-29, src/olmo1/reduce.py:1-34, src/exaone/softmax.py:1-47, src/exaone/plan.py:1-12, src/exaone/loads.py:1-41, src/exaone/keys.py:1-19.
